# Will this change to a Trainium2 kernel pass its check?

The kernel runs 3 model parts in a row (eva02, sana, gemma270) on the 8 cores of one Trainium2 chip. It is written with Tile and Bass and kept as a source tree under src/, which a build step joins into one file. The check builds it, runs it in the instruction-level simulator with the race detector on, and compares the outputs with a reference. The source before the change passes.

## The change

~~~diff
--- a/src/eva02/attention.py
+++ b/src/eva02/attention.py
@@ -30,7 +30,6 @@
     mx.unit(0, 1, 0)
     pr.finish((V, 1), range(3, 8))
     cache.load_values(env, s, t, s.pe, pr.last)
-    env.stream.lift("values", s, s.pe, pr.last)
     mx.unit(1, 1, 1)
     pr.values(0, 6, pr.free[6])
     mx.unit(2, 1, 0)
--- a/src/eva02/gate.py
+++ b/src/eva02/gate.py
@@ -24,6 +24,8 @@
             done.append(s.pe.sig(v))
             if tile:
                 env.stream.give(s, loads[j][i][0], done[i])
+        if n == 2:
+            env.stream.lift("h_mlp", s, s.pe, done[0])
         out = t["hid"][:, tile, j * 448:j * 448 + 448]
         s.act.wait(s.pe, done[0])
         if n - 3 in hid:
--- a/src/sana/layer.py
+++ b/src/sana/layer.py
@@ -12,16 +12,9 @@
     mx = attend.mix(env, s, t, q, bd)
     norm = mlp.out_projection(env, s, t, mx)
     free = cache.turn_keys(env, s, t, 3, [0, 1, 2])
-    h2 = mlp.second_norm(env, s, t, norm, free)
-    mlp.keep_residual(env, s, t)
-    env.nc.scalar.preload_act_table_set("gelu_apprx_tanh_and_others")
-    up = []
-    own = mlp.up(env, s, t, 0, t["h2T_s"], up, (0, 1, 2), free + [h2[5]], False, h2)
-    s.hold(*own[7], env.arena.pairs[0])
-    s.hold(*own[11], env.arena.pairs[1], t["hidT_s"])
+    mlp.second_norm(env, s, t, norm, free)
     s.uses(*(t[n] for n in ("xh_s", "hT_s", "every", "qT", "bd", "mix_s", "mixT", "rden", "y")))
     s.uses(env.consts.half, env.vec_b.cols, env.rows.tile)
-    return up
 def enter_section(env, t, ex, loads):
     with env.lanes.section("s_enter") as s:
         enter.run(env, s, t, hidden.down_own(env, s, t, loads))
@@ -29,25 +22,27 @@
     env.stream.settle()
 def attention_section(env, t, ex):
     with env.lanes.section("s_attention") as s:
-        up = attention(env, s, t)
+        attention(env, s, t)
     ex.to_partner("h2_s", t["h2T_s_par"][:], t["h2T_s"][:])
     env.stream.settle()
-    return up
-def mlp_sections(env, t, ex, up):
+def mlp_sections(env, t, ex):
     section, nc = env.lanes.section, env.nc
     with section("s_up") as s:
-        down = []
-        spin(nc, s, env.arena, 4, env.consts.ident, t["h2T_s"][:, 0:4, :].rearrange("p a b -> p (a b)"), 8, [])
-        par = mlp.up(env, s, t, 1, t["h2T_s_par"], up, (4, 5, 6), [], True)
-        done = mlp.down(env, s, t, 1, down, (7, 0, 1), par, False, [])
+        nc.scalar.preload_act_table_set("gelu_apprx_tanh_and_others")
+        up, down, x3 = [], [], mlp.keep_residual(env, s, t)
+        own = mlp.up(env, s, t, 0, t["h2T_s"], up, (0, 1, 2), [], False)
+        spin(nc, s, env.arena, 4, env.consts.ident, t["h2T_s"][:, 0:4, :].rearrange("p a b -> p (a b)"), 3, [])
+        par = mlp.up(env, s, t, 1, t["h2T_s_par"], up, (3, 4, 5), [x3[2]], True)
+        done = mlp.down(env, s, t, 1, down, (6, 7, 0), par, False, [own[3]])
         for n in range(3):
             cols, lane = slice(n * 384, n * 384 + 384), (s.dve, s.act, s.dve)[n]
             lane.wait(s.pe, done[n])
-            src = env.arena.bank((7, 0, 1)[n])[:, 0:384]
+            src = env.arena.bank((6, 7, 0)[n])[:, 0:384]
             v = lane.sig(nc.scalar.copy(t["part_s"][:, cols], src) if lane is s.act else nc.vector.tensor_copy(t["part_s"][:, cols], src))
             s.hold(lane, v, t["part_s"], env.arena.pairs[3], env.arena.pairs[0])
         nc.scalar.preload_act_table_set("abs_reciprocal_sqrt_and_small")
-        s.hold(*par[11], env.arena.pairs[2], env.arena.pairs[3], t["hidT_s"])
+        s.hold(*own[11], env.arena.pairs[1])
+        s.hold(*par[11], env.arena.pairs[1], env.arena.pairs[2], t["hidT_s"])
         s.uses(t["h2T_s"], t["h2T_s_par"], env.vec_b.cols, env.consts.half)
     ex.to_partner("part_s", t["part_s_in"][:], t["part_s"][:])
     env.stream.settle()
--- a/src/sana/mlp.py
+++ b/src/sana/mlp.py
@@ -21,23 +21,21 @@
     nc, ar, xh, v = env.nc, env.arena, t["xh_s"], env.vec_b
     q = [norm.apply(xh[:, n * 384:n * 384 + 384], ar.bank(5 + n)[:, 0:384]) for n in range(3)]
     tiles = [(xh[:, k * 128:k * 128 + 128], q[k // 3], v("s_g_m", k), v("s_b_m", k), t["h2T_s"][:, k, :]) for k in range(9)]
-    got = Turner(nc, s, ar, env.consts.ident, tiles, [3, 4, 2, 3, 4], free, lanes=(s.act, s.dve)).all()
-    s.hold_all(got[-3:], t["h2T_s"], ar.pairs[1], ar.pairs[2])
-    s.act.wait(*q[2])
-    return got
+    got = Turner(nc, s, ar, env.consts.ident, tiles, [3, 4, 0, 1, 2], free, lanes=(s.act, s.dve)).all()
+    s.hold(*q[2], ar.pairs[2], ar.pairs[3])
+    for i, bank in enumerate((3, 4, 0, 1, 2)):
+        s.hold(*got[min(2 * i + 1, 8)], ar.pairs[bank // 2], t["h2T_s"])
 def keep_residual(env, s, t):
     out = []
     for n in range(3):
         out.append((s.act, s.act.sig(env.nc.scalar.copy(t["x3"][:, n * 384:n * 384 + 384], env.arena.bank(5 + n)[:, 0:384]))))
-    s.hold(*out[2], t["x3"], env.arena.pairs[2], env.arena.pairs[3])
+    s.hold(*out[2], t["x3"])
     return out
-def up(env, s, t, tile, src, loads, banks, free, give, ready=()):
+def up(env, s, t, tile, src, loads, banks, free, give):
     nc, ar, v, got, width = env.nc, env.arena, env.vec_b, [], lambda m: 128 if m < 11 else 32
     for w in free:
         s.pe.wait(*w)
     for k in range(9):
-        for x in ready[k:k + 1]:
-            s.pe.wait(*x)
         if k % 2 == 0 and len(loads) < 5:
             loads.append(env.stream.take(s))
         w = loads[k // 2][1][:, k % 2]
--- a/src/schedule.py
+++ b/src/schedule.py
@@ -14,9 +14,8 @@
     eva, sana, st = eva02_loads.loads(e), sana_loads.loads(s), env.stream
     st.add(eva[:1])
     st.fence("start")
-    st.add(eva[1:4])
-    st.fence("values")
-    st.add(eva[4:10])
+    st.add(eva[1:10])
+    st.fence("h_mlp")
     st.add(gemma_loads.keys(g, 0))
     st.add(eva[10:])
     st.add(gemma_loads.keys(g, 1))
@@ -38,9 +37,9 @@
         ex = exchange.Exchange(env.tc, cc)
         sana_layer.enter_section(env, t, ex, eva02_layer.run(env, t, ex))
         y0.send(ex)
-        up = sana_layer.attention_section(env, t, ex)
+        sana_layer.attention_section(env, t, ex)
         y0.store(ex)
-        sana_layer.mlp_sections(env, t, ex, up)
+        sana_layer.mlp_sections(env, t, ex)
         y1.send(ex)
         y1.store(ex)
         gemma_layer.attention_section(env, t, ex)
~~~

## Review

The diff moves a stream.lift call from src/eva02/attention.py to src/eva02/gate.py and renames its fence from "values" to "h_mlp". Where in src/ are lift, fence, give, take and settle defined, where are lift and fence called, and does another fence or lift carry either name?

~~~text
$ grep -rnE '\.lift\(|\.fence\(|def (lift|fence|give|take|settle|add|hold|hold_all|uses|keep_residual|up|spin|finish)\b|class (Turner|Stream)|h_mlp' src
src/sana/layer.py:11:    env.stream.lift("states", s, s.pe, s.pe.n)
src/sana/mlp.py:28:def keep_residual(env, s, t):
src/sana/mlp.py:34:def up(env, s, t, tile, src, loads, banks, free, give, ready=()):
src/schedule.py:16:    st.fence("start")
src/schedule.py:18:    st.fence("values")
src/schedule.py:24:    st.fence("stats")
src/schedule.py:30:    st.fence("states")
src/common/turn.py:2:class Turner:
src/common/norm.py:18:    def finish(self):
src/common/warm.py:1:def spin(nc, s, arena, bank, lhsT, rhs, n, ready):
src/common/stream.py:5:class Stream:
src/common/stream.py:13:    def add(self, loads):
src/common/stream.py:15:    def fence(self, name):
src/common/stream.py:17:    def lift(self, name, s, lane, count):
src/common/stream.py:54:    def take(self, s):
src/common/stream.py:60:    def give(self, s, n, count):
src/common/stream.py:64:    def settle(self):
src/common/lanes.py:21:    def hold(self, lane, n, *tensors):
src/common/lanes.py:23:    def hold_all(self, waits, *tensors):
src/common/lanes.py:26:    def uses(self, *tensors):
src/common/exchange.py:4:NAMES = ("h0", "h1", "h2", "h3", "mix", "h_mlp", "stats", "part", "states", "h2_s", "part_s", "tokens", "x2", "parts", "y0", "y1")
src/eva02/layer.py:15:    ex.to_partner("h_mlp", t["h2T_par"][:], t["h2T"][:])
src/eva02/project.py:18:    def finish(self, u, ks=range(8)):
src/eva02/attention.py:14:    env.stream.lift("start", s, s.pe, pr.last)
src/eva02/attention.py:33:    env.stream.lift("values", s, s.pe, pr.last)
src/eva02/hidden.py:45:                env.stream.lift("stats", s, s.pe, s.pe.n)
~~~

The grep showed fence and lift pairs for start, values, stats and states, with definitions in src/common/stream.py; "h_mlp" occurs otherwise as an exchange name in src/common/exchange.py and src/eva02/layer.py. How does src/common/stream.py place slots, count fences, and block on a lift or take?

~~~text
$ cat -n src/common/stream.py | sed -n '1,75p'
1	from src.common.arena import BF16, SLOTS, SLOT
2	class Load:
3	    def __init__(self, shape, parts):
4	        self.shape, self.parts = shape, parts
5	class Stream:
6	    def __init__(self, tc, arena):
7	        self.nc, self.arena = tc.nc, arena
8	        self.filled = [tc.alloc_semaphore(f"filled{i}") for i in range(SLOTS)]
9	        self.level = [0] * SLOTS
10	        self.slots = [arena.place(f"slot{i}", [128, SLOT // 2], BF16, "ring", i * SLOT) for i in range(SLOTS)]
11	        self.fences = {}
12	        self.loads, self.issued, self.taken, self.credit, self.target = [], 0, 0, {}, {}
13	    def add(self, loads):
14	        self.loads += loads
15	    def fence(self, name):
16	        self.fences[name] = len(self.loads)
17	    def lift(self, name, s, lane, count):
18	        del self.fences[name]
19	        self.pump(s, after=(lane, count))
20	    def slot(self, n):
21	        return self.slots[n % SLOTS]
22	    def view(self, n):
23	        shape = self.loads[n].shape
24	        size = 1
25	        for d in shape:
26	            size *= d
27	        flat = self.slot(n)[:, 0:size]
28	        if len(shape) == 1:
29	            return flat
30	        names = " ".join("abc"[:len(shape)])
31	        return flat.rearrange(f"p ({names}) -> p {names}", **dict(zip("abc", shape)))
32	    def pump(self, s, upto=None, after=None):
33	        if after:
34	            self.nc.sync.wait_ge(after[0].sem, after[1])
35	        while self.issued < min([upto or len(self.loads), len(self.loads), *self.fences.values()]):
36	            n = self.issued
37	            if n >= SLOTS:
38	                if n - SLOTS not in self.credit:
39	                    return
40	                lane, count = self.credit[n - SLOTS]
41	                if lane is not None:
42	                    self.nc.sync.wait_ge(lane.sem, count)
43	            view = self.view(n)
44	            for pick, src in self.loads[n].parts:
45	                self.nc.sync.dma_start(out=pick(view), in_=src).then_inc(self.filled[n % SLOTS], 16)
46	                self.level[n % SLOTS] += 16
47	            self.target[n] = self.level[n % SLOTS]
48	            s.hold(s.pe, max(s.pe.n, 1), self.slot(n))
49	            self.issued += 1
50	    def peek(self, n):
51	        return self.view(n)
52	    def landed(self, n):
53	        return self.filled[n % SLOTS], self.target[n]
54	    def take(self, s):
55	        n = self.taken
56	        self.taken += 1
57	        s.pe.wait_dma(self.filled[n % SLOTS], self.target[n])
58	        s.late.append((self.slot(n), lambda: n in self.credit))
59	        return n, self.view(n)
60	    def give(self, s, n, count):
61	        self.credit[n] = (s.pe, count)
62	        s.hold(s.pe, count, self.slot(n))
63	        self.pump(s)
64	    def settle(self):
65	        self.credit = {n: (None, 0) for n in self.credit}
66	def by_rows(src, k0, k1, pick=lambda v: v, cols=None, step=1):
67	    src = src[:, :] if cols is None else src[:, cols]
68	    out = []
69	    for k in range(k0, k1, step):
70	        n = min(step, k1 - k)
71	        part = src[k * 128:(k + n) * 128, :].rearrange("(k p) c -> p k c", k=n)
72	        out.append((lambda v, a=k - k0, b=k - k0 + n: pick(v)[:, a:b], part))
73	    return out
~~~

Stream.lift deletes a fence at trace time and, through pump, gives nc.sync a wait on a lane count (lines 17-34); take at line 57 reads target[n], so tracing a take of a load not yet issued fails. Next, since hold, uses and wait decide the moved holds in src/sana/layer.py: what do they do in src/common/lanes.py, and how do counts behave across sections?

~~~text
$ cat -n src/common/lanes.py | sed -n '1,80p'
1	from contextlib import contextmanager
2	class Lane:
3	    def __init__(self, eng, sem):
4	        self.eng, self.sem, self.n, self.seen = eng, sem, 0, {}
5	    def sig(self, inst):
6	        inst.then_inc(self.sem, 1)
7	        self.n += 1
8	        return self.n
9	    def wait(self, other, n):
10	        if n > self.seen.get(id(other), 0):
11	            self.seen[id(other)] = n
12	            self.eng.wait_ge(other.sem, n)
13	    def wait_dma(self, sem, n):
14	        self.eng.wait_ge(sem, n)
15	class Section:
16	    def __init__(self, nc, sems):
17	        self.pe, self.act, self.dve, self.pool = (
18	            Lane(e, s) for e, s in zip((nc.tensor, nc.scalar, nc.vector, nc.gpsimd), sems)
19	        )
20	        self.done, self.all, self.late, self.norm_read = {}, [], [], {}
21	    def hold(self, lane, n, *tensors):
22	        self.done.setdefault((lane.sem, n), []).extend(t[:] for t in tensors)
23	    def hold_all(self, waits, *tensors):
24	        for w in waits:
25	            self.hold(*w, *tensors)
26	    def uses(self, *tensors):
27	        self.all.extend(tensors)
28	    def close(self):
29	        for tensor, given in self.late:
30	            if not given():
31	                self.hold(self.pe, self.pe.n, tensor)
32	        lanes = [x for x in (self.pe, self.act, self.dve, self.pool) if x.n]
33	        for x in lanes:
34	            self.hold(x, x.n, *self.all)
35	        return self.done
36	class Lanes:
37	    def __init__(self, tc):
38	        self.tc = tc
39	        self.sets = [[tc.alloc_semaphore(f"{e}{i}") for e in ("pe", "act", "dve", "pool")] for i in range(2)]
40	        self.turn = 0
41	    @contextmanager
42	    def section(self, name):
43	        s = Section(self.tc.nc, self.sets[self.turn])
44	        self.turn ^= 1
45	        done = {}
46	        with self.tc.tile_critical(name=name, done=done):
47	            yield s
48	            done.update(s.close())
~~~

Lanes.py showed that Section.hold records tensors under a lane count, uses records them under final counts, and two semaphore sets alternate. The diff rewrites src/sana/mlp.py's second_norm, keep_residual and up. On which banks does each read or write, and which waits does up lose when ready is removed?

~~~text
$ cat -n src/sana/mlp.py | sed -n '1,80p'
1	from src.common.norm import RowNorm
2	from src.common.ops import ADD, FN
3	from src.common.turn import Turner
4	from src.common.warm import spin
5	def out_projection(env, s, t, mx):
6	    nc, ar = env.nc, env.arena
7	    norm = RowNorm(env, s, "s_m", 1e-5)
8	    loads = [env.stream.take(s) for _ in range(3)]
9	    for n in range(3):
10	        for k in range(9):
11	            s.pe.wait(*mx[k])
12	            v = nc.tensor.matmul(ar.bank(5 + n)[:, 0:384], t["mixT"][:, k, :], loads[k // 3][1][:, k % 3, n * 384:n * 384 + 384], start=False, stop=k == 8)
13	        p = s.pe.sig(v)
14	        norm.chunk(ar.bank(5 + n)[:, 0:384], (s.pe, p))
15	    for n, _ in loads:
16	        env.stream.give(s, n, p)
17	    norm.finish()
18	    spin(nc, s, ar, 0, env.consts.ident, t["mixT"][:].rearrange("p a b -> p (a b)")[:, 0:512], 7, [])
19	    return norm
20	def second_norm(env, s, t, norm, free):
21	    nc, ar, xh, v = env.nc, env.arena, t["xh_s"], env.vec_b
22	    q = [norm.apply(xh[:, n * 384:n * 384 + 384], ar.bank(5 + n)[:, 0:384]) for n in range(3)]
23	    tiles = [(xh[:, k * 128:k * 128 + 128], q[k // 3], v("s_g_m", k), v("s_b_m", k), t["h2T_s"][:, k, :]) for k in range(9)]
24	    got = Turner(nc, s, ar, env.consts.ident, tiles, [3, 4, 2, 3, 4], free, lanes=(s.act, s.dve)).all()
25	    s.hold_all(got[-3:], t["h2T_s"], ar.pairs[1], ar.pairs[2])
26	    s.act.wait(*q[2])
27	    return got
28	def keep_residual(env, s, t):
29	    out = []
30	    for n in range(3):
31	        out.append((s.act, s.act.sig(env.nc.scalar.copy(t["x3"][:, n * 384:n * 384 + 384], env.arena.bank(5 + n)[:, 0:384]))))
32	    s.hold(*out[2], t["x3"], env.arena.pairs[2], env.arena.pairs[3])
33	    return out
34	def up(env, s, t, tile, src, loads, banks, free, give, ready=()):
35	    nc, ar, v, got, width = env.nc, env.arena, env.vec_b, [], lambda m: 128 if m < 11 else 32
36	    for w in free:
37	        s.pe.wait(*w)
38	    for k in range(9):
39	        for x in ready[k:k + 1]:
40	            s.pe.wait(*x)
41	        if k % 2 == 0 and len(loads) < 5:
42	            loads.append(env.stream.take(s))
43	        w = loads[k // 2][1][:, k % 2]
44	        for m in list(range(8)) + ([11, 8, 9, 10] if k == 8 else [8, 9, 10, 11]):
45	            p = width(m)
46	            ps = ar.bank(banks[m // 4])[0:p, m % 4 * 128:m % 4 * 128 + 128]
47	            x = nc.tensor.matmul(ps, w[:, m * 128:m * 128 + p], src[:, k, :], start=k == 0 and m % 4 == 0, stop=k == 8 and m in (3, 7, 10))
48	        n = s.pe.sig(x)
49	        if give and (k % 2 or k == 8):
50	            env.stream.give(s, loads[k // 2][0], n)
51	    s.act.wait(s.pe, n)
52	    for m in range(12):
53	        p = width(m)
54	        ps = ar.bank(banks[m // 4])[0:p, m % 4 * 128:m % 4 * 128 + 128]
55	        a = s.act.sig(nc.scalar.activation(out=t["hidT_s"][0:p, tile, m, :], in_=ps, func=FN.Gelu_apprx_tanh, bias=v("s_b_mup", m)[0:p], scale=1.0))
56	        got.append((s.act, a))
57	    return got
58	def down(env, s, t, tile, loads, banks, hid, bias, free):
59	    nc, ar, done = env.nc, env.arena, {}
60	    for w in free:
61	        s.pe.wait(*w)
62	    for n in range(3):
63	        if bias:
64	            env.rows.open(env.consts.ones, ar.bank(banks[n])[:, 0:384], "s_b_mdown", slice(n * 384, n * 384 + 384))
65	    for k in range(12):
66	        if k % 3 == 0 and len(loads) < 4:
67	            loads.append(env.stream.take(s))
68	        if hid:
69	            s.pe.wait(*hid[k])
70	        p = 128 if k < 11 else 32
71	        for n in range(3):
72	            x = nc.tensor.matmul(ar.bank(banks[n])[:, 0:384], t["hidT_s"][0:p, tile, k, :], loads[k // 3][1][0:p, k % 3, n * 384:n * 384 + 384], start=not bias and k == 0, stop=k == 11)
73	            if k == 11:
74	                done[n] = s.pe.sig(x)
75	    return done
~~~

The mlp lines 36-51 showed that up reads its source tile after the free and ready waits and the DMA wait of any take, and line 24 that second_norm hands Turner from src/common/turn.py a bank list. Hazard A: banks 0, 1, 2 overwritten in Turner before turn_keys readers finish. Hazard B: holds naming the wrong turn. How does Turner rotate banks, apply free, and sign its lanes?

~~~text
$ cat -n src/common/turn.py | sed -n '1,45p'
1	from src.common.ops import ADD, FN, MULT
2	class Turner:
3	    def __init__(self, nc, s, arena, ident, tiles, banks, free=(), lanes=None):
4	        self.nc, self.s, self.arena, self.ident, self.tiles, self.banks = nc, s, arena, ident, tiles, banks
5	        self.got, self.readers, self.free, self.lanes = [], {}, free, lanes or (s.dve, s.act)
6	    def pair(self, i):
7	        nc, s, bank = self.nc, self.s, self.banks[i % len(self.banks)]
8	        for w in self.readers.get(bank, self.free):
9	            s.pe.wait(*w)
10	        part = self.tiles[2 * i:2 * i + 2]
11	        for j, (src, ready, *_) in enumerate(part):
12	            s.pe.wait(*ready)
13	            p = src.shape[-1]
14	            v = nc.tensor.transpose(self.arena.bank16(bank)[0:p, j * 128:j * 128 + 128], src, self.ident)
15	        n = s.pe.sig(v)
16	        lane = self.lanes[i % len(self.lanes)]
17	        lane.wait(s.pe, n)
18	        for j, (src, ready, g, b, dst) in enumerate(part):
19	            ps = self.arena.bank16(bank)[0:src.shape[-1], j * 128:j * 128 + 128]
20	            if lane is s.act:
21	                v = nc.scalar.activation(out=dst, in_=ps, func=FN.Identity, scale=g, bias=b) if g is not None else nc.scalar.copy(dst, ps)
22	            elif g is not None:
23	                v = nc.vector.tensor_scalar(out=dst, in0=ps, scalar1=g, scalar2=b, op0=MULT, op1=ADD)
24	            else:
25	                v = nc.vector.tensor_copy(dst, ps)
26	            self.got.append((lane, lane.sig(v)))
27	        self.readers[bank] = [self.got[-1]]
28	    def all(self):
29	        for i in range(-(-len(self.tiles) // 2)):
30	            self.pair(i)
31	        return self.got
~~~

Turner waits free on the first use of each bank (lines 8-9), and pair i uses the i-th bank of the list, so the five banks get got[1], got[3], got[5], got[7], got[8], matching the new holds. The free waits themselves remain open. Hazard C: the h_mlp fence. In src/eva02/gate.py, named in the diff, which loads are taken before n==2, and can done[0] be reached?

~~~text
$ cat -n src/eva02/gate.py | sed -n '1,55p'
1	from src.common.ops import FN, MULT
2	ORDER = (((0, 0), 2), ((0, 1), 3), ((1, 0), 0), ((1, 1), 1), ((0, 2), 2), ((1, 2), 3))
3	def products(env, s, t, loads, first, last):
4	    nc, ar, c = env.nc, env.arena, env.consts
5	    silu, hid, read = {}, {}, {}
6	    if first == 0:
7	        s.act.wait(*env.normed)
8	        a = s.act.sig(nc.scalar.copy(t["x2"][:], ar.pairs[0][:, :]))
9	        s.hold(s.act, a, t["x2"], ar.pairs[0])
10	    for n in range(first, last):
11	        (tile, j), pair = ORDER[n]
12	        src, banks, done = t[("h2T", "h2T_par")[tile]], (2 * pair, 2 * pair + 1), []
13	        if j not in loads:
14	            loads[j] = [env.stream.take(s) for _ in range(2)]
15	        for w in read.get(pair, []):
16	            s.pe.wait(*w)
17	        for i in range(2):
18	            env.rows.open(c.ones, ar.bank(banks[i])[:, 0:448], ("e_b_gate", "e_b_up")[i], slice(j * 448, j * 448 + 448))
19	        for i in range(2):
20	            for k in range(8):
21	                if first == 0:
22	                    s.pe.wait(*env.h2[k])
23	                v = nc.tensor.matmul(ar.bank(banks[i])[:, 0:448], src[:, k, :], loads[j][i][1][:, k, :], start=False, stop=k == 7)
24	            done.append(s.pe.sig(v))
25	            if tile:
26	                env.stream.give(s, loads[j][i][0], done[i])
27	        out = t["hid"][:, tile, j * 448:j * 448 + 448]
28	        s.act.wait(s.pe, done[0])
29	        if n - 3 in hid:
30	            s.act.wait(s.dve, hid[n - 3])
31	        silu[n] = s.act.sig(nc.scalar.activation(out=t["silu"][:, n % 3], in_=ar.bank(banks[0])[:, 0:448], func=FN.Silu))
32	        s.dve.wait(s.pe, done[1])
33	        s.dve.wait(s.act, silu[n])
34	        hid[n] = s.dve.sig(nc.vector.tensor_tensor(out=out, in0=ar.bank(banks[1])[:, 0:448], in1=t["silu"][:, n % 3], op=MULT))
35	        s.dve.wait(s.dve, hid[n])
36	        stat = s.dve.sig(nc.vector.bn_stats(out=t["stat"][:, tile, 6 * j:6 * j + 6], in_=out))
37	        read[pair] = [(s.act, silu[n]), (s.dve, hid[n])]
38	    for pair, readers in read.items():
39	        s.hold_all(readers, ar.pairs[pair])
40	    s.hold(s.dve, stat, t["stat"], t["hid"], t["silu"])
41	def rest(env, s, t, loads):
42	    products(env, s, t, loads, 2, 6)
43	    env.nc.scalar.preload_act_table_set("abs_reciprocal_sqrt_and_small")
44	    s.uses(t["h2T"], t["h2T_par"], env.consts.half, env.rows.tile)
~~~

Gate.py lines 10-26 and ORDER put the third column's take at n equal to 4, after n equal to 2, so the order of lift and take there is sound. Hazard D: loads four to nine now issue after "start", and stream.py line 10 places slots in "ring". What else is placed in "ring", at what offsets, and how many SLOTS exist?

~~~text
$ grep -rnE 'SLOTS?\b|"ring"|arena\.place|def place|def (turn_keys|load_values|run|loads|keys)\b|nc\.sync|st\.add|"x3"|"h2T_s"|"hidT_s"|h2T_s_par"' src
src/sana/layer.py:19:    own = mlp.up(env, s, t, 0, t["h2T_s"], up, (0, 1, 2), free + [h2[5]], False, h2)
src/sana/layer.py:21:    s.hold(*own[11], env.arena.pairs[1], t["hidT_s"])
src/sana/layer.py:33:    ex.to_partner("h2_s", t["h2T_s_par"][:], t["h2T_s"][:])
src/sana/layer.py:40:        spin(nc, s, env.arena, 4, env.consts.ident, t["h2T_s"][:, 0:4, :].rearrange("p a b -> p (a b)"), 8, [])
src/sana/layer.py:41:        par = mlp.up(env, s, t, 1, t["h2T_s_par"], up, (4, 5, 6), [], True)
src/sana/layer.py:50:        s.hold(*par[11], env.arena.pairs[2], env.arena.pairs[3], t["hidT_s"])
src/sana/layer.py:51:        s.uses(t["h2T_s"], t["h2T_s_par"], env.vec_b.cols, env.consts.half)
src/sana/layer.py:58:        x = s.dve.sig(nc.vector.tensor_tensor(out=t["x3"][:], in0=t["x3"][:], in1=t["part_s_in"][:], op=ADD))
src/sana/layer.py:64:            y.append((s.dve, s.dve.sig(nc.vector.tensor_tensor(out=t["y1"][:, cols], in0=t["x3"][:, cols], in1=env.arena.bank(2 + n)[:, 0:384], op=ADD))))
src/sana/layer.py:67:        s.uses(t["x3"], t["part_s_in"], t["hidT_s"], env.rows.tile, env.consts.half, *env.arena.pairs[1:4])
src/sana/mlp.py:23:    tiles = [(xh[:, k * 128:k * 128 + 128], q[k // 3], v("s_g_m", k), v("s_b_m", k), t["h2T_s"][:, k, :]) for k in range(9)]
src/sana/mlp.py:25:    s.hold_all(got[-3:], t["h2T_s"], ar.pairs[1], ar.pairs[2])
src/sana/mlp.py:31:        out.append((s.act, s.act.sig(env.nc.scalar.copy(t["x3"][:, n * 384:n * 384 + 384], env.arena.bank(5 + n)[:, 0:384]))))
src/sana/mlp.py:32:    s.hold(*out[2], t["x3"], env.arena.pairs[2], env.arena.pairs[3])
src/sana/mlp.py:55:        a = s.act.sig(nc.scalar.activation(out=t["hidT_s"][0:p, tile, m, :], in_=ps, func=FN.Gelu_apprx_tanh, bias=v("s_b_mup", m)[0:p], scale=1.0))
src/sana/mlp.py:72:            x = nc.tensor.matmul(ar.bank(banks[n])[:, 0:384], t["hidT_s"][0:p, tile, k, :], loads[k // 3][1][0:p, k % 3, n * 384:n * 384 + 384], start=not bias and k == 0, stop=k == 11)
src/sana/plan.py:13:    "x3": ([128, 1152], F32, "work", 26752),
src/sana/plan.py:14:    "hidT_s": ([128, 2, 12, 128], BF16, "work", 31360),
src/sana/plan.py:15:    "h2T_s": ([128, 9, 128], BF16, "work", 37888),
src/sana/plan.py:19:    "h2T_s_par": ([128, 9, 128], BF16, "land", 11104),
src/sana/enter.py:70:def run(env, s, t, last):
src/sana/loads.py:4:def loads(g):
src/schedule.py:15:    st.add(eva[:1])
src/schedule.py:17:    st.add(eva[1:4])
src/schedule.py:19:    st.add(eva[4:10])
src/schedule.py:20:    st.add(gemma_loads.keys(g, 0))
src/schedule.py:21:    st.add(eva[10:])
src/schedule.py:22:    st.add(gemma_loads.keys(g, 1))
src/schedule.py:23:    st.add(sana[:5])
src/schedule.py:25:    st.add(sana[5:9])
src/schedule.py:26:    st.add(gemma_loads.keys(g, 2))
src/schedule.py:27:    st.add(sana[9:12])
src/schedule.py:28:    st.add(gemma_loads.keys(g, 3))
src/schedule.py:29:    st.add(sana[12:15])
src/schedule.py:31:    st.add(sana[15:])
src/schedule.py:32:    st.add(gemma_loads.weights(g))
src/schedule.py:33:def run(env, outs):
src/schedule.py:35:    t = env.arena.place_all(eva02_plan.PLAN | sana_plan.PLAN | gemma_plan.plan())
src/common/rowbias.py:5:        self.tile = arena.place(name, [128, width], BF16, region, at)
src/common/norm.py:3:    p = lambda n, w, o: arena.place(f"{name}_{n}", [128, w], F32, "consts", at + o)
(86 lines in all)
~~~

The grep showed eva[4:10], keys(g, 0), eva[10:] in schedule.py lines 19-21, but cut off before arena.py, so SLOTS and ring neighbours are unresolved. The x3 write moved later, into s_up; src/sana/plan.py line 13 places the tile. In src/eva02/layer.py, found earlier by its h_mlp line, are keys group 0 taken before gate.rest lifts?

~~~text
$ cat -n src/eva02/layer.py | sed -n '1,50p'
1	from src.eva02 import attention, gate, hidden, mlp_in, own_norm
2	from src.gemma270 import cache
3	def run(env, t, ex):
4	    section, g = env.lanes.section, lambda n: env.ins["eva02_" + n]
5	    with section("e_norm") as s:
6	        own_norm.run(env, s, t, g)
7	    for i in range(4):
8	        ex.to_partner(f"h{i}", t[f"b{i}"][:], t[f"a{i}"][:])
9	    with section("e_attention") as s:
10	        attention.run(env, s, t)
11	    ex.swap("mix", t["own"][:], t["mix"][:])
12	    env.stream.settle()
13	    with section("e_out") as s:
14	        loads = mlp_in.run(env, s, t)
15	    ex.to_partner("h_mlp", t["h2T_par"][:], t["h2T"][:])
16	    env.stream.settle()
17	    with section("e_gate") as s:
18	        gate.rest(env, s, t, loads)
19	    ex.to_partner("stats", t["stat_par"][:], t["stat"][:])
20	    env.stream.settle()
21	    with section("e_down") as s:
22	        s.hold_all(cache.turn_keys(env, s, t, 0, [2, 3], lanes=(s.act, s.dve)), env.arena.pairs[1])
23	        loads = hidden.down_partner(env, s, t)
24	    ex.to_partner("part", t["part_in"][:], t["part_out"][:])
25	    env.stream.settle()
26	    return loads
~~~

Layer.py line 22 has turn_keys group 0 in e_down, after gate.rest in e_gate, so those takes follow the lift. Hazard D remains: slots of loads four to nine may share bytes with a tile read in e_attention between "start" and "values". What does the arena set for SLOTS, SLOT and regions?

~~~text
$ grep -rnE '^SLOTS?\b|SLOTS, SLOT|^[A-Z_]+ *[,=].*[0-9]|"ring"|ring|def (turn_keys|load_values|place|place_all|pe)|"(values|v_[a-z0-9_]+|vals[a-z0-9_]*|keys[a-z0-9_]*)": \(' src/common/arena.py
3:SLOT, SLOTS = 7168, 14
4:SIZES = {"consts": 6656, "rows": 5120, "cache": 34816, "land": 19520, "work": 46272, "ring": SLOTS * SLOT}
5:REGIONS, TOTAL = {}, 0
14:    def place(self, name, shape, dtype, region, at):
21:    def place_all(self, plan):
~~~

Arena.py gives SLOTS 14 and SLOT 7168, so loads four to nine take bytes 28672 (4 x 7168) onward in the ring, with no reuse credit needed. Hazard D now turns on ring neighbours. Which tiles, over all of src/, are placed in "ring", and at what offsets?

~~~text
$ grep -rnE '"ring"|'"'"'ring'"'"'|REGIONS\[|def place_all' src
src/common/arena.py:4:SIZES = {"consts": 6656, "rows": 5120, "cache": 34816, "land": 19520, "work": 46272, "ring": SLOTS * SLOT}
src/common/arena.py:7:    REGIONS[_name] = (TOTAL, _size)
src/common/arena.py:18:        start, length = REGIONS[region]
src/common/arena.py:21:    def place_all(self, plan):
src/common/stream.py:10:        self.slots = [arena.place(f"slot{i}", [128, SLOT // 2], BF16, "ring", i * SLOT) for i in range(SLOTS)]
~~~

The placement found for the word "ring" in arena.py and stream.py is the slots, which closes the neighbour hazard by region name. Hazards A and E stay: whether turn_keys returns every bank reader, and whether load_values leans on the sync wait that lift gave. Where in src/gemma270/cache.py, imported by layer.py, do both act?

~~~text
$ grep -rnE . src/gemma270/cache.py
1:from src.gemma270.loads import KEY_TILES
2:def load_values(env, s, t, lane, n):
3:    nc = env.nc
4:    nc.sync.wait_ge(lane.sem, n)
5:    for b in range(2):
6:        src = env.ins["gemma270_v_past"][b, 0].rearrange("(p t) e -> p t e", p=128)
7:        for a in range(0, 17, 6):
8:            tiles = slice(a, min(a + 6, 17))
9:            nc.sync.dma_start(out=t["V"][:, b, tiles], in_=src[:, tiles]).then_inc(env.sem("values"), 16)
10:    s.uses(t["V"])
11:def turn_keys(env, s, t, i, banks, free=(), lanes=None):
12:    nc, ar = env.nc, env.arena
13:    b, t0, t1 = KEY_TILES[i]
14:    load, w = env.stream.take(s)
15:    lanes, read, n = lanes or (s.act,), {}, 0
16:    for j in range(2):
17:        for a in range(t0, t1, 4):
18:            z, bank, lane = min(a + 4, t1), banks[n % len(banks)], lanes[n % len(lanes)]
19:            for x in read.get(bank, free):
20:                s.pe.wait(*x)
21:            for k in range(a, z):
22:                v = nc.tensor.transpose(ar.bank16(bank)[:, (k - a) * 128:(k - a) * 128 + 128], w[:, k - t0, j * 128:j * 128 + 128], env.consts.ident)
23:            p = s.pe.sig(v)
24:            lane.wait(s.pe, p)
25:            dst, src = t["KT"][:, b, j, a * 128:z * 128], ar.bank16(bank)[:, 0:(z - a) * 128]
26:            read[bank] = [(lane, lane.sig(nc.scalar.copy(dst, src) if lane is s.act else nc.vector.tensor_copy(dst, src)))]
27:            n += 1
28:    env.stream.give(s, load, p)
29:    s.uses(t["KT"])
30:    return [x for r in read.values() for x in r]
~~~

Load_values waits on sync itself at line 4, and turn_keys returns the last reader of each bank it used (lines 26-30), which closes A for those banks. Hazards F and G remain: several counts for one tensor in done, and sync passing lift on a stale count when sets alternate in lanes.py. What do the docs say of tile_critical, done, and clearing?

~~~text
$ grep -rnE 'tile_critical|critical section|\bdone\b.*(sem|count|tensor|tile)|(clear|reset|zero).*semaphore|semaphore.*(clear|reset|zero)' docs
(library or docs, not printed)
~~~

The docs lines showed that a tile under several keys finishes when all are reached and that values count from section entry; this answers F and, likely, G, since how Tile resets a shared semaphore was not read. Row norm's lanes and src/eva02/attention.py were not opened, so these stay open. Does the changed kernel pass the check?

## Verdict

1. The change issues loads four to nine after "start", holds later loads until gate n equal to 2, gives second_norm five banks, and moves own up and the x3 copy into s_up.
2. Ring: SLOTS is 14 (arena.py 3) and the ring placement found by name is the slots (stream.py 10), so loads four to nine reuse nothing. load_values keeps its own sync wait (cache.py 4).
3. Takes: gate takes its third column at n equal to 4, after the lift; turn_keys group 0 comes in e_down (layer.py 22). The lift waits for done[0] from PE, which needs no later load.
4. Turner: first use of each bank waits on free (turn.py 8-9), the last readers of the banks turn_keys used (cache.py 26-30). Pairs end at got 1, 3, 5, 7, 8, as held; the docs say all keys must be reached.
5. s_up: par in banks 3, 4, 5 and down in 6, 7 follow the PE wait on x3[2]; down in bank 0 follows own[3], the last reader of its four columns (mlp.py 52-56, 60-61). ACT's copies precede its gelu waits, so no cycle appears.
6. The heaviest risk is the cross-section read of banks 5 to 7: q[2] holds pairs 2 and 3, and Turner writes none of those banks. The lane of q and semaphore resetting were not read, so they stay open but likely harmless. The result is likely a pass.

Forecast: passes.

## The check

~~~text
tile_stack_eva02_sana_gemma270.py: 42 modules, 1774 lines
Relative error of output 0 in the simulator: 4.780e-03
Relative error of output 1 in the simulator: 4.270e-03
Relative error of output 2 in the simulator: 5.732e-03
1 passed
~~~

## What the pass rests on

The run passed, with relative errors near 0.005 for all three outputs. The safety likely rests most on the x3[2] wait of PE before par takes banks 3, 4 and 5, since the x3 copies now read banks 5 to 7 in s_up. Where do the docs describe a RaceCondition?

~~~text
$ grep -rnE 'RaceCondition|race detector|SemaphoreRace' docs
(library or docs, not printed)
~~~

The changed section of src/sana/layer.py bears on the same wait. In what order do own up, spin, par and down stand in s_up, and does another wait come between the x3 copies and the first matmul of par?

~~~text
$ cat -n src/sana/layer.py | sed -n '1,65p'
1	from src.common.ops import ADD
2	from src.eva02 import hidden
3	from src.gemma270 import cache, hand
4	from src.common.warm import spin
5	from src.sana import attend, enter, mlp
6	def attention(env, s, t):
7	    q = attend.query(env, s, t)
8	    attend.open_residual(env, s, t)
9	    free = cache.turn_keys(env, s, t, 2, [3, 4], lanes=(s.act, s.dve))
10	    bd = attend.gather_states(env, s, t, free)
11	    env.stream.lift("states", s, s.pe, s.pe.n)
12	    mx = attend.mix(env, s, t, q, bd)
13	    norm = mlp.out_projection(env, s, t, mx)
14	    free = cache.turn_keys(env, s, t, 3, [0, 1, 2])
15	    mlp.second_norm(env, s, t, norm, free)
16	    s.uses(*(t[n] for n in ("xh_s", "hT_s", "every", "qT", "bd", "mix_s", "mixT", "rden", "y")))
17	    s.uses(env.consts.half, env.vec_b.cols, env.rows.tile)
18	def enter_section(env, t, ex, loads):
19	    with env.lanes.section("s_enter") as s:
20	        enter.run(env, s, t, hidden.down_own(env, s, t, loads))
21	    ex.gather("states", t["every"][:], t["state"][:], block=True)
22	    env.stream.settle()
23	def attention_section(env, t, ex):
24	    with env.lanes.section("s_attention") as s:
25	        attention(env, s, t)
26	    ex.to_partner("h2_s", t["h2T_s_par"][:], t["h2T_s"][:])
27	    env.stream.settle()
28	def mlp_sections(env, t, ex):
29	    section, nc = env.lanes.section, env.nc
30	    with section("s_up") as s:
31	        nc.scalar.preload_act_table_set("gelu_apprx_tanh_and_others")
32	        up, down, x3 = [], [], mlp.keep_residual(env, s, t)
33	        own = mlp.up(env, s, t, 0, t["h2T_s"], up, (0, 1, 2), [], False)
34	        spin(nc, s, env.arena, 4, env.consts.ident, t["h2T_s"][:, 0:4, :].rearrange("p a b -> p (a b)"), 3, [])
35	        par = mlp.up(env, s, t, 1, t["h2T_s_par"], up, (3, 4, 5), [x3[2]], True)
36	        done = mlp.down(env, s, t, 1, down, (6, 7, 0), par, False, [own[3]])
37	        for n in range(3):
38	            cols, lane = slice(n * 384, n * 384 + 384), (s.dve, s.act, s.dve)[n]
39	            lane.wait(s.pe, done[n])
40	            src = env.arena.bank((6, 7, 0)[n])[:, 0:384]
41	            v = lane.sig(nc.scalar.copy(t["part_s"][:, cols], src) if lane is s.act else nc.vector.tensor_copy(t["part_s"][:, cols], src))
42	            s.hold(lane, v, t["part_s"], env.arena.pairs[3], env.arena.pairs[0])
43	        nc.scalar.preload_act_table_set("abs_reciprocal_sqrt_and_small")
44	        s.hold(*own[11], env.arena.pairs[1])
45	        s.hold(*par[11], env.arena.pairs[1], env.arena.pairs[2], t["hidT_s"])
46	        s.uses(t["h2T_s"], t["h2T_s_par"], env.vec_b.cols, env.consts.half)
47	    ex.to_partner("part_s", t["part_s_in"][:], t["part_s"][:])
48	    env.stream.settle()
49	    with section("s_down") as s:
50	        done = mlp.down(env, s, t, 0, down, (2, 3, 4), None, True, [])
51	        for n, _ in down:
52	            env.stream.give(s, n, done[2])
53	        x = s.dve.sig(nc.vector.tensor_tensor(out=t["x3"][:], in0=t["x3"][:], in1=t["part_s_in"][:], op=ADD))
54	        y = []
55	        s.dve.wait(s.dve, x)
56	        for n in range(3):
57	            cols = slice(n * 384, n * 384 + 384)
58	            s.dve.wait(s.pe, done[n])
59	            y.append((s.dve, s.dve.sig(nc.vector.tensor_tensor(out=t["y1"][:, cols], in0=t["x3"][:, cols], in1=env.arena.bank(2 + n)[:, 0:384], op=ADD))))
60	        s.hold(*y[2], t["y1"])
61	        hand.turn_last_rows(env, s, t, y[0:2], 6, [])
62	        s.uses(t["x3"], t["part_s_in"], t["hidT_s"], env.rows.tile, env.consts.half, *env.arena.pairs[1:4])
63	    ex.swap("tokens", t["x_in"][:], t["hand"][:].rearrange("p s k b -> p s (k b)"), block=True)
64	    env.stream.settle()
~~~

Layer.py lines 32-35 put x3 copies, own up, spin and par in that order, and the one wait printed there before par is x3[2]. The docs search pointed to memories/02-psum.md line 206 on bank conflicts. What do the lines around it say of access to one bank?

~~~text
$ cat -n docs/trainium-docs/memories/02-psum.md | sed -n '180,212p'
(library or docs, not printed)
~~~

The PSUM page says that the race detector enforces an order between two engines for each bank and 32-partition quadrant, whatever the bytes. This patch empties par's free list at layer.py line 35. Does the detector report PE's write of bank 5 against ACT's x3 copy?

The wait on x3[2] makes PE hold the par half of up until ACT has copied banks 5, 6 and 7 into x3. The par call uses banks 3, 4 and 5, and its first matmul on bank 5 (k 0, m 8) has start set, over the residual. Own up waits on no ACT count of s_up before that. Without the wait, PE and ACT reach bank 5 with no order between them, so the race detector should stop the run on bank 5; down's own[3] wait comes after the par matmuls.

~~~diff
--- a/src/sana/layer.py
+++ b/src/sana/layer.py
@@ -32,7 +32,7 @@
         up, down, x3 = [], [], mlp.keep_residual(env, s, t)
         own = mlp.up(env, s, t, 0, t["h2T_s"], up, (0, 1, 2), [], False)
         spin(nc, s, env.arena, 4, env.consts.ident, t["h2T_s"][:, 0:4, :].rearrange("p a b -> p (a b)"), 3, [])
-        par = mlp.up(env, s, t, 1, t["h2T_s_par"], up, (3, 4, 5), [x3[2]], True)
+        par = mlp.up(env, s, t, 1, t["h2T_s_par"], up, (3, 4, 5), [], True)
         done = mlp.down(env, s, t, 1, down, (6, 7, 0), par, False, [own[3]])
         for n in range(3):
             cols, lane = slice(n * 384, n * 384 + 384), (s.dve, s.act, s.dve)[n]
~~~

The build should succeed and the race detector should stop the run in s_up, with RaceCondition or PsumBankConflict, between ACT's copy at src/sana/mlp.py line 31 and PE's matmul of up on bank 5.

~~~text
tile_stack_eva02_sana_gemma270.py: 42 modules, 1774 lines
E   concourse.bass_interp.WorkerRaceCondition: Worker process crashed during simulation: 1 (exit code 1), 3 (exit code 1), 8 (exit code 1)
E   Worker 1 raised bass_rust.PsumBankConflict: PSUM bank conflict (core 0): PE WRITE(pair2) and the earlier Activation READ(pair2) both use PSUM bank 5, partitions 0-31, and nothing orders them: the earlier instruction is Activation instruction #116 and engine PE is only synchronized with Activation instructions through #115. Two engines may not access one 2048-byte PSUM bank within the same 32-partition quadrant at the same time, reads included and whether or not their bytes overlap (here partitions 0-127 on Activation and 0-127 on PE): the bank is one single-ported RAM per partition and the hardware does not arbitrate. On trn2 the NEFF runs to completion and NRT reports TRAINIUM_NC_ERROR_TYPE_PSUM_COLLISION (NRT_EXEC_COMPLETED_WITH_ERR, code 1004), a colliding read can return corrupted data and a colliding Activation or DVE write is mostly dropped; measured for every pairing of a PE write, an Activation read or write and a DVE read or write in one block, clean across quadrants and across banks. Order the two with a semaphore wait, or put them on different banks. (neuron-cc's sched
E   Prior Instruction I-7103 : ACT TensorCopy wait:S[DMAHOSTGEN1_88]>=48 out=[dt.float32@timed_kernel/x3_193_set:[[1152, 128], [1, 384]]] in=[dt.float32@pair2_set+512:[[1024, 128], [1, 384]]]  update:S[act1]++1 layer=timed_kernel
E   Current Instruction I-7243 :  PE Matmult out=[dt.float32@pair2_set+512:[[1024, 128], [1, 128]]] in=[dt.bfloat16@timed_kernel/h2T_s_par_199_set:[[1152, 128], [1, 128]], dt.bfloat16@timed_kernel/slot2_96_set+1024:[[3584, 128], [1, 128]]] start_tensor_calc=True stop_tensor_calc=False tile_size=(128, 128) tile_position=(0, 0)  layer=timed_kernel
E   Prior READ AP: PhysicalAccessPattern(ap=[[1024, 128], [1, 384]], offset=512, dtype=dt.float32, dynamic_ap_info=None, memref='pair2', memsetref='pair2_set', shape_register=None, bass_ap=None)
E   Current WRITE AP: PhysicalAccessPattern(ap=[[1024, 128], [1, 128]], offset=512, dtype=dt.float32, dynamic_ap_info=None, memref='pair2', memsetref='pair2_set', shape_register=None, bass_ap=None)
E   Prior Instruction Traceback:
E     File "test_sim_stack_eva02_sana_gemma270.py", line 1161, in test_tile_stack_eva02_sana_gemma270
E       _rtest()
E     File "test_sim_stack_eva02_sana_gemma270.py", line 867, in test_tile_stack_eva02_sana_gemma270
E       _ret = tile_stack_eva02_sana_gemma270_kernel(tc, ins, outs)
E     File "src/main.py:17, in tile_stack_eva02_sana_gemma270_kernel
E       schedule__run(common_env__Env(tc, common_arena__Arena(tc.nc, ctx), ins), outs)
E     File "src/schedule.py:42, in schedule__run
E       sana_layer__mlp_sections(env, t, ex)
E     File "src/sana/layer.py:32, in sana_layer__mlp_sections
E       up, down, x3 = [], [], sana_mlp__keep_residual(env, s, t)
E     File "src/sana/mlp.py:31, in sana_mlp__keep_residual
E       out.append((s.act, s.act.sig(env.nc.scalar.copy(t["x3"][:, n * 384:n * 384 + 384], env.arena.bank(5 + n)[:, 0:384]))))
E   Current Instruction Traceback:
E     File "test_sim_stack_eva02_sana_gemma270.py", line 1161, in test_tile_stack_eva02_sana_gemma270
E       _rtest()
E     File "test_sim_stack_eva02_sana_gemma270.py", line 867, in test_tile_stack_eva02_sana_gemma270
E       _ret = tile_stack_eva02_sana_gemma270_kernel(tc, ins, outs)
E     File "src/main.py:17, in tile_stack_eva02_sana_gemma270_kernel
E       schedule__run(common_env__Env(tc, common_arena__Arena(tc.nc, ctx), ins), outs)
E     File "src/schedule.py:42, in schedule__run
E       sana_layer__mlp_sections(env, t, ex)
E     File "src/sana/layer.py:35, in sana_layer__mlp_sections
E       par = sana_mlp__up(env, s, t, 1, t["h2T_s_par"], up, (3, 4, 5), [], True)
E     File "src/sana/mlp.py:45, in sana_mlp__up
E       x = nc.tensor.matmul(ps, w[:, m * 128:m * 128 + p], src[:, k, :], start=k == 0 and m % 4 == 0, stop=k == 8 and m in (3, 7, 10))
E   (The other workers' errors are in this exception's `raised`, and on stderr.)
1 failed
~~~

## Why

In src/sana/layer.py, keep_residual now stands in s_up, where ACT copies banks 5 to 7 into x3, and par's matmuls write banks 3, 4 and 5. The x3[2] entry in par's free list makes PE wait for those copies before it overwrites bank 5. The changed kernel passed; with that entry removed, PsumBankConflict named PE's matmul (src/sana/mlp.py line 45) and ACT's copy (line 31) on bank 5 of pair2, with nothing ordering them. The runs do not isolate the h_mlp fence, Turner's five banks or the new holds.

Par's write of bank 5 held with the x3 copy in the earlier section s_attention and pairs 2 and 3 held on its count, as before the change, and with the copy in s_up behind the x3[2] wait; it failed with the copy in s_up and that wait removed.

Read before the verdict: src/common/stream.py:1-75, src/common/lanes.py:1-80, src/sana/mlp.py:1-80, src/common/turn.py:1-45, src/eva02/gate.py:1-55, src/eva02/layer.py:1-50.
